# Will this change to a Trainium2 kernel pass its check?

The kernel runs 3 model parts in a row (bertb, ebf, cerebras) on the 8 cores of one Trainium2 chip. It is written with Tile and Bass and kept as a source tree under src/, which a build step joins into one file. The check builds it, runs it in the instruction-level simulator with the race detector on, and compares the outputs with a reference. The source before the change passes.

## The change

~~~diff
--- a/src/bertb/ffn.py
+++ b/src/bertb/ffn.py
@@ -96,20 +96,18 @@
             if h == 23 or (h % 6 == 5 and i == ORDER[1]):
                 op.then_inc(s.pe, 1)
     return n._replace(pe=n.pe + 29, act=n.act + 24)
-def norm_m(k, n):
+def norm_m(k, n, i, pe):
     nc, s, t = k.nc, k.s, k.t
+    m = TILES[i][1]
+    col = lambda c: t["stat"][0:m, 16 * i + c : 16 * i + c + 1]
+    ps, tmp = pair(k, 4 + 2 * i, m), t["tmp"][0:m, i, :]
     nc.vector.wait_ge(s.first["bcast"], 32)
-    for o, i in enumerate(ORDER):
-        m = TILES[i][1]
-        dve, pool = n.dve + 5 * o, n.pool + 2 * o
-        col = lambda c: t["stat"][0:m, 16 * i + c : 16 * i + c + 1]
-        ps, tmp = pair(k, 4 + 2 * i, m), t["tmp"][0:m, i, :]
-        nc.vector.wait_ge(s.pe, n.pe - 1 + o)
-        norm.stats(nc, s, dve, pool, ps, t["stat"], m, 16 * i, EPS, t["par"], shift=False)
-        nc.vector.wait_ge(s.dve, dve + 3)
-        nc.vector.scalar_tensor_tensor(halves(tmp), ps, col(norm.MEAN), halves(t["gm_bm"][0:m, 0, :]), ALU.subtract, ALU.mult).then_inc(s.dve, 1)
-        nc.vector.wait_ge(s.dve, dve + 4)
-        nc.vector.wait_ge(s.pool, pool + 2)
-        nc.vector.scalar_tensor_tensor(t["y0"][0:m, i, :], tmp, col(norm.RSTD), t["gm_bm"][0:m, 1, :], ALU.mult, ALU.add).then_inc(s.dve, 1)
-    return n._replace(dve=n.dve + 10, pool=n.pool + 4)
+    nc.vector.wait_ge(s.pe, pe)
+    norm.stats(nc, s, n.dve, n.pool, ps, t["stat"], m, 16 * i, EPS, t["par"], shift=False)
+    nc.vector.wait_ge(s.dve, n.dve + 3)
+    nc.vector.scalar_tensor_tensor(halves(tmp), ps, col(norm.MEAN), halves(t["gm_bm"][0:m, 0, :]), ALU.subtract, ALU.mult).then_inc(s.dve, 1)
+    nc.vector.wait_ge(s.dve, n.dve + 4)
+    nc.vector.wait_ge(s.pool, n.pool + 2)
+    nc.vector.scalar_tensor_tensor(t["y0"][0:m, i, :], tmp, col(norm.RSTD), t["gm_bm"][0:m, 1, :], ALU.mult, ALU.add).then_inc(s.dve, 1)
+    return n._replace(dve=n.dve + 5, pool=n.pool + 2)
 
--- a/src/ebf/attend.py
+++ b/src/ebf/attend.py
@@ -2,6 +2,7 @@
 from src.common import stream
 from src.common.mm import accumulate
 from src.common.types import ACT, ALU, AX
+from src.ebf import conv
 from src.ebf.config import HEAD, HEADS, LOC
 def rows_of(tensor, head):
     return tensor[64 * (head % 2) : 64 * (head % 2) + 64]
@@ -37,47 +38,69 @@
     ).then_inc(att["ex"], 1)
 def turn(k, n, h):
     nc, att, t = k.nc, k.s.att, k.t
+    copied = "rc" if h % 2 else "mx"
     nc.tensor.wait_ge(att["ex"], ATT["ex"] + h + 1)
     if h >= 2:
-        nc.tensor.wait_ge(att["mx"], ATT["mx"] + h - 1)
+        nc.tensor.wait_ge(att[copied], ATT[copied] + h // 2)
     for g in range(6):
         op = nc.tensor.transpose(k.arena.bank16(4 + h % 2, 128, 128, 128 * g), t["prob"][:, h % 2, 128 * g : 128 * g + 128], t["ident"][:])
     op.then_inc(att["st"], 1)
-    nc.vector.wait_ge(att["st"], ATT["st"] + h + 1)
+def copy(k, n, h):
+    engine = k.nc.scalar if h % 2 else k.nc.vector
+    att, t = k.s.att, k.t
+    engine.wait_ge(att["st"], ATT["st"] + h + 1)
     if h >= 2:
-        nc.vector.wait_ge(att["av"], ATT["av"] + h - 1)
-    nc.vector.tensor_copy(t["probT"][:, h % 2].rearrange("p g q -> p (g q)"), k.arena.bank16(4 + h % 2, 128, 768)).then_inc(att["mx"], 1)
+        engine.wait_ge(att["av"], ATT["av"] + h - 1)
+    dst, src = t["probT"][:, h % 2].rearrange("p g q -> p (g q)"), k.arena.bank16(4 + h % 2, 128, 768)
+    if h % 2:
+        k.nc.scalar.copy(dst, src).then_inc(att["rc"], 1)
+    else:
+        k.nc.vector.tensor_copy(dst, src).then_inc(att["mx"], 1)
 def product(k, n, h):
     nc, s, att, t = k.nc, k.s, k.s.att, k.t
     if h in (0, 6):
         nc.tensor.wait_ge(s.rx[f"val{h // 6}"], 16)
-    nc.tensor.wait_ge(att["mx"], ATT["mx"] + h + 1)
+    copied = "rc" if h % 2 else "mx"
+    nc.tensor.wait_ge(att[copied], ATT[copied] + h // 2 + 1)
     ps = k.arena.bank(6, 128, HEAD, HEAD * h)
     accumulate(nc, ps, [(t["probT"][:, h % 2, g, :], t["value_all"][:, g, HEAD * h : HEAD * h + HEAD]) for g in range(6)]).then_inc(att["av"], 1)
 def emit(k, n):
     nc, s, att, t = k.nc, k.s, k.s.att, k.t
-    nc.tensor.wait_ge(s.dve, n.dve)
     nc.tensor.wait_ge(s.act, n.act)
     nc.vector.memset(t["prob"][96:128], 0.0).then_inc(s.dve, 1)
     nc.scalar.wait_ge(s.dve, n.dve + 1)
+    nc.tensor.wait_ge(s.dve, n.dve + 1)
     score(k, n, 0)
     score(k, n, 1)
     exponential(k, n, 0)
     for h in range(HEADS):
         if h + 1 < HEADS:
             exponential(k, n, h + 1)
-        turn(k, n, h)
         if h + 2 < HEADS:
             score(k, n, h + 2)
+        if h == 1:
+            conv.taps(k, n.pe, n.dve + 1, 0, 7)
+        elif h == 3:
+            conv.taps(k, n.pe + 2, n.dve + 2, 1, 7)
+        elif h == 5:
+            conv.taps(k, n.pe + 3, n.dve + 3, 2, 7)
+        elif h == 7:
+            conv.project(k, n.pe + 4, n.dve + 4, 0, 7)
+        turn(k, n, h)
+        copy(k, n, h)
+        if h == 8:
+            nc.tensor.wait_ge(s.dve, n.dve + 7)
         if h:
             product(k, n, h - 1)
     product(k, n, HEADS - 1)
     sums = t["max_sum"][:, 12:24]
     nc.vector.wait_ge(att["ex"], ATT["ex"] + HEADS)
     nc.vector.reciprocal(sums, sums).then_inc(s.dve, 1)
-    nc.vector.wait_ge(s.dve, n.dve + 2)
+    nc.vector.wait_ge(s.dve, n.dve + 8)
     nc.vector.wait_ge(att["av"], ATT["av"] + HEADS)
     mix = k.arena.bank(6, LOC, 768).rearrange("p (h e) -> p h e", h=HEADS)
-    nc.vector.tensor_tensor(t["mixn"][0:LOC, :].rearrange("p (h e) -> p h e", h=HEADS), mix, sums.unsqueeze(2).broadcast_to([LOC, HEADS, HEAD]), ALU.mult).then_inc(s.dve, 1)
-    return n._replace(pe=n.pe + 2, dve=n.dve + 3)
+    each = sums.unsqueeze(2).broadcast_to([LOC, HEADS, HEAD])
+    nc.vector.tensor_tensor(t["mixn"][0:LOC, :].rearrange("p (h e) -> p h e", h=HEADS), mix, each, ALU.mult).then_inc(s.dve, 1)
+    conv.project(k, n.pe + 6, n.dve + 9, 1, 5)
+    return n._replace(pe=n.pe + 7, dve=n.dve + 12)
 
--- a/src/ebf/conv.py
+++ b/src/ebf/conv.py
@@ -1,46 +1,31 @@
 from src.common import stream
 from src.common.mm import accumulate, cols
-from src.common.types import ACT, ALU
+from src.common.types import ALU
 from src.common.vec import column
 from src.ebf.config import MID, NEAR, TAPS
-def taps(k, n):
+def taps(k, pe, dve, g, bank):
     nc, s, t = k.nc, k.s, k.t
-    nc.tensor.wait_ge(s.dve, n.dve)
-    nc.tensor.wait_ge(s.pool, n.pool)
-    nc.vector.wait_ge(s.act, n.act)
-    for g in range(3):
-        if g == 2:
-            nc.tensor.wait_ge(s.dve, n.dve + 1)
-        for c in range(4 * g, 4 * g + 4):
-            u = t["uT"][:, c, :].rearrange("p (g q) -> p g q", g=3)
-            ps = k.arena.bank(6 + g % 2, 128, MID, MID * (c % 4))
-            op = accumulate(nc, ps, [(t["dg7"][:, c, j, :], u[:, :, j : j + NEAR]) for j in range(TAPS)])
-        op.then_inc(s.pe, 1)
-        nc.vector.wait_ge(s.pe, n.pe + g + 1)
-        chunks = slice(4 * g, 4 * g + 4)
-        a = t["aT"][:, chunks, :].rearrange("p c (g q) -> p c g q", g=3)[:, :, :, 3:37]
-        conv = k.arena.bank(6 + g % 2, 128, 4 * MID).rearrange("p (c g q) -> p c g q", c=4, g=3)
-        nc.vector.tensor_tensor(t["gated"][:, chunks, :].rearrange("p c (g q) -> p c g q", g=3), a, conv, ALU.mult).then_inc(s.dve, 1)
-    return n._replace(pe=n.pe + 3, dve=n.dve + 3)
-def project(k, n):
+    nc.tensor.wait_ge(s.dve, dve)
+    for c in range(4 * g, 4 * g + 4):
+        u = t["uT"][:, c, :].rearrange("p (g q) -> p g q", g=3)
+        op = accumulate(nc, k.arena.bank(bank, 128, MID, MID * (c % 4)), [(t["dg7"][:, c, j, :], u[:, :, j : j + NEAR]) for j in range(TAPS)])
+    op.then_inc(s.pe, 1)
+    nc.vector.wait_ge(s.pe, pe + 1)
+    chunks = slice(4 * g, 4 * g + 4)
+    a = t["aT"][:, chunks, :].rearrange("p c (g q) -> p c g q", g=3)[:, :, :, 3:37]
+    conv = k.arena.bank(bank, 128, 4 * MID).rearrange("p (c g q) -> p c g q", c=4, g=3)
+    nc.vector.tensor_tensor(t["gated"][:, chunks, :].rearrange("p c (g q) -> p c g q", g=3), a, conv, ALU.mult).then_inc(s.dve, 1)
+def project(k, pe, dve, g, bank):
     nc, s, t = k.nc, k.s, k.t
     bias = cols(t["vec"], column("ebf_b_out"), 6)
+    nc.tensor.wait_ge(s.dve, dve)
     for b in range(2):
         stream.arrived(nc.tensor, s, k.u[f"ebf_out{b}"])
-    nc.tensor.wait_ge(s.dve, n.dve)
-    nc.tensor.wait_ge(s.act, n.act)
-    for m in range(6):
-        if m >= 4:
-            nc.tensor.wait_ge(s.act if m % 2 else s.dve, (n.act if m % 2 else n.dve) + m // 2 - 1)
-        ps = k.arena.bank(m % 4, 128, MID)
+    for m in range(3 * g, 3 * g + 3):
         w = lambda c: k.u[f"ebf_out{c // 6}"].tensor[:, c % 6, 128 * m : 128 * m + 128]
-        accumulate(nc, ps, [(w(c), t["gated"][:, c, :]) for c in range(12)]).then_inc(s.pe, 1)
-        dst = t["pairT"][:, 6 + m, :]
-        if m % 2:
-            nc.scalar.wait_ge(s.pe, n.pe + m + 1)
-            nc.scalar.activation(out=dst, in_=ps, func=ACT.Identity, bias=bias[m]).then_inc(s.act, 1)
-        else:
-            nc.vector.wait_ge(s.pe, n.pe + m + 1)
-            nc.vector.tensor_scalar(dst, ps, bias[m], None, ALU.add).then_inc(s.dve, 1)
-    return n._replace(pe=n.pe + 6, dve=n.dve + 3, act=n.act + 3)
+        op = accumulate(nc, k.arena.bank(bank, 128, MID, MID * (m % 3)), [(w(c), t["gated"][:, c, :]) for c in range(12)])
+    op.then_inc(s.pe, 1)
+    nc.vector.wait_ge(s.pe, pe + 1)
+    for m in range(3 * g, 3 * g + 3):
+        nc.vector.tensor_scalar(t["pairT"][:, 6 + m, :], k.arena.bank(bank, 128, MID, MID * (m % 3)), bias[m], None, ALU.add).then_inc(s.dve, 1)
 
--- a/src/ebf/gate.py
+++ b/src/ebf/gate.py
@@ -4,7 +4,7 @@
 from src.common.vec import column
 from src.ebf.config import CH, EPS, LOC
 ORDER = tuple(range(12, 24)) + tuple(range(12))
-SUM_AT = 18
+SUM_AT, VAR_AT = 13, 20
 def up(k, n):
     nc, s, t = k.nc, k.s, k.t
     bias = cols(t["vec"], column("ebf_b_in"), 24)
@@ -12,6 +12,8 @@
         if i == SUM_AT:
             sum_channels(k, n)
             center(k, n)
+        if i == VAR_AT:
+            variance(k, n)
         w = k.u[f"ebf_in{h // 6}"]
         if h % 6 == 0:
             stream.arrived(nc.tensor, s, w)
@@ -22,11 +24,12 @@
             nc.tensor.wait_ge(s.act, n.act)
         ps = k.arena.bank(i % 4, 128, LOC)
         accumulate(nc, ps, [(w.tensor[:, c, 128 * (h % 6) : 128 * (h % 6) + 128], t["hgT"][:, c, :]) for c in range(6)]).then_inc(s.pe, 1)
-        nc.scalar.wait_ge(s.pe, n.pe + i + 1 + (i >= SUM_AT))
+        nc.scalar.wait_ge(s.pe, n.pe + i + 1 + (i >= SUM_AT) + (i >= VAR_AT))
         dst = t["uT"][:, h - 12, :] if h >= 12 else t["aT"][:, h, :]
         nc.scalar.activation(out=dst, in_=ps, func=ACT.Gelu_apprx_tanh, bias=bias[h]).then_inc(s.act, 1)
-    scale(k, n)
-    return n._replace(pe=n.pe + 27, act=n.act + 24, dve=n.dve + 20, pool=n.pool + 1)
+    nc.tensor.wait_ge(s.dve, n.dve + 5)
+    accumulate(nc, k.arena.bank(4, 128, LOC), [(t["ones_f"][0:LOC, :], t["diag_g"][:])]).then_inc(s.pe, 1)
+    return n._replace(pe=n.pe + 27, act=n.act + 24, dve=n.dve + 5, pool=n.pool + 1)
 def sum_channels(k, n):
     k.nc.tensor.wait_ge(k.s.act, n.act + 12)
     ones = k.t["ones"][:, 0:128]
@@ -41,27 +44,31 @@
     nc.vector.tensor_tensor(t["cT"][:], t["uT"][:], everywhere(t["mean_g"][:]), ALU.subtract).then_inc(s.dve, 1)
     nc.vector.wait_ge(s.dve, n.dve + 2)
     nc.vector.tensor_tensor(t["sq"][:], t["cT"][:], t["cT"][:], ALU.mult).then_inc(s.dve, 1)
-def scale(k, n):
+def variance(k, n):
     nc, s, t = k.nc, k.s, k.t
     nc.tensor.wait_ge(s.dve, n.dve + 3)
     var = k.arena.bank(5, LOC, 1)
     accumulate(nc, var, [(t["sq"][:, c, :], t["ones"][:, 0:1]) for c in range(12)]).then_inc(s.pe, 1)
-    nc.vector.wait_ge(s.pe, n.pe + 26)
+    nc.vector.wait_ge(s.pe, n.pe + VAR_AT + 2)
     nc.vector.tensor_scalar(t["var_g"][:, 0:1], var, 1.0 / CH, EPS, ALU.mult, ALU.add).then_inc(s.dve, 1)
     nc.gpsimd.wait_ge(s.dve, n.dve + 4)
     nc.gpsimd.tensor_tensor(t["var_g"][:, 1:2], t["var_g"][:, 0:1], t["par"][0:LOC, 4:5], ALU.pow).then_inc(s.pool, 1)
     nc.vector.wait_ge(s.pool, n.pool + 1)
     nc.vector.tensor_scalar(t["diag_g"][:], t["ident"][0:LOC, 0:LOC], t["var_g"][:, 1:2], None, ALU.mult).then_inc(s.dve, 1)
-    nc.tensor.wait_ge(s.dve, n.dve + 5)
-    rstd = k.arena.bank(4, 128, LOC)
-    accumulate(nc, rstd, [(t["ones_f"][0:LOC, :], t["diag_g"][:])]).then_inc(s.pe, 1)
-    nc.vector.wait_ge(s.pe, n.pe + 27)
-    nc.vector.tensor_tensor(t["cT"][:], t["cT"][:], everywhere(rstd), ALU.mult).then_inc(s.dve, 1)
+def scale(k, n):
+    nc, s, t = k.nc, k.s, k.t
+    nc.vector.wait_ge(s.pe, n.pe)
+    nc.vector.tensor_tensor(t["cT"][:], t["cT"][:], everywhere(k.arena.bank(4, 128, LOC)), ALU.mult).then_inc(s.dve, 1)
     gain, bias = cols(t["vec"], column("ebf_g_s"), 12), cols(t["vec"], column("ebf_b_s"), 12)
-    nc.vector.wait_ge(s.dve, n.dve + 6)
-    for c in range(12):
+    nc.vector.wait_ge(s.dve, n.dve + 1)
+    nc.scalar.wait_ge(s.dve, n.dve + 1)
+    for c in range(7):
         nc.vector.tensor_scalar(t["uT"][:, c, :], t["cT"][:, c, :], gain[c], bias[c], ALU.mult, ALU.add).then_inc(s.dve, 1)
-    nc.vector.wait_ge(s.dve, n.dve + 18)
+    for c in range(7, 12):
+        nc.scalar.activation(out=t["uT"][:, c, :], in_=t["cT"][:, c, :], func=ACT.Identity, bias=bias[c], scale=gain[c]).then_inc(s.act, 1)
+    nc.vector.wait_ge(s.dve, n.dve + 8)
+    nc.vector.wait_ge(s.act, n.act + 5)
     for side, edge in ((2, slice(0, 4)), (3, slice(LOC - 4, LOC))):
         nc.vector.tensor_scalar(t["uT"][:, :, edge], t["uT"][:, :, edge], t["par"][:, side : side + 1], None, ALU.mult).then_inc(s.dve, 1)
+    return n._replace(dve=n.dve + 10, act=n.act + 5)
 
--- a/src/ebf/merge.py
+++ b/src/ebf/merge.py
@@ -8,7 +8,7 @@
     nc, s, t = k.nc, k.s, k.t
     w = k.u["ebf_o"]
     bias = cols(t["vec"], column("ebf_b_o"), 6)
-    nc.tensor.wait_ge(s.dve, n.dve)
+    nc.tensor.wait_ge(s.dve, n.dve - 3)
     for c in range(6):
         op = nc.tensor.transpose(k.arena.bank16(c // 3, 128, LOC, LOC * (c % 3)), t["mixn"][0:LOC, 128 * c : 128 * c + 128], t["ident"][0:LOC, 0:LOC])
         if c % 3 == 2:
--- a/src/ebf/norm_in.py
+++ b/src/ebf/norm_in.py
@@ -5,10 +5,10 @@
 def emit(k, n):
     nc, s, t = k.nc, k.s, k.t
     x = t["y0"][0:LOC, 1, :]
-    nc.vector.wait_ge(s.dve, n.dve - 5)
-    norm.stats(nc, s, n.dve, n.pool, halves(x), t["stat"], LOC, 0, EPS, t["par"])
+    nc.vector.wait_ge(s.dve, n.dve)
+    norm.stats(nc, s, n.dve, n.pool, halves(x), t["stat"], LOC, 16, EPS, t["par"])
     nc.scalar.wait_ge(s.pool, n.pool + 3)
-    norm.normalize(nc, s, t["xhat"][:], x, t["stat"], LOC, 0)
+    norm.normalize(nc, s, t["xhat"][:], x, t["stat"], LOC, 16)
     nc.tensor.wait_ge(s.act, n.act + 1)
     transpose.to_psum(nc, s, k.arena, t["xhat"], t["ident"], LOC, (0, 1))
     nc.vector.wait_ge(s.pe, n.pe + 1)
--- a/src/ebf/plan.py
+++ b/src/ebf/plan.py
@@ -7,12 +7,10 @@
 PE_NORM = before.PE_END
 PE_KEYS = PE_NORM + 2
 PE_VALUES = PE_KEYS + 6
-PE_QUERIES = PE_VALUES + 2
-PE_GATE = PE_QUERIES + 6
-PE_CONV = PE_GATE + 27
-PE_GATE_OUT = PE_CONV + 3
-PE_ATTEND = PE_GATE_OUT + 6
-PE_PROJECT = PE_ATTEND + 2
+PE_GATE = PE_VALUES + 2
+PE_QUERIES = PE_GATE + 27
+PE_ATTEND = PE_QUERIES + 6
+PE_PROJECT = PE_ATTEND + 7
 PE_MERGE = PE_PROJECT + 8
 PE_NORM_M = PE_MERGE + 4
 PE_UP = PE_NORM_M + 2
@@ -68,17 +66,17 @@
     rows = lambda name, r0, r1: ins[f"ebf_w_{name}"][r0:r1, :].rearrange("(k p) n -> p k n", p=128)
     out = [
         Unit("ebf_k", [128, 6, D], by_chunks(w("k", 0, D), 3), PE_VALUES),
-        Unit("ebf_v", [128, 6, D], by_chunks(w("v", 0, D), 3), PE_QUERIES),
-        Unit("ebf_q", [128, 6, D], by_chunks(w("q", 0, D), 3), PE_GATE),
+        Unit("ebf_v", [128, 6, D], by_chunks(w("v", 0, D), 3), PE_GATE),
     ]
-    for b, done in ((2, 6), (3, 12), (0, 18), (1, 25)):
+    for b, done in ((2, 6), (3, 12), (0, 19), (1, 26)):
         out.append(Unit(f"ebf_in{b}", [128, 6, D], by_chunks(w("in", D * b, D * b + D), 3), PE_GATE + done))
-    for b in range(2):
-        out.append(Unit(f"ebf_out{b}", [128, 6, D], by_chunks(rows("out", D * b, D * b + D), 3), PE_ATTEND))
+    out.append(Unit("ebf_q", [128, 6, D], by_chunks(w("q", 0, D), 3), PE_ATTEND))
     for b in range(2):
         window = lambda q: bass.AP(pbpad, pid * -32 + (736 - 256 * (2 - q) + 6 * b * PB), [[1, 40], [PB, 6], [1, D]])
         parts = [(slice(40 * q, 40 * q + 40), window(q)) for q in range(3)]
-        out.append(Unit(f"ebf_bias{b}", [LOC, 6, D], parts[0:2], PE_ATTEND + b + 1, parts[2]))
+        out.append(Unit(f"ebf_bias{b}", [LOC, 6, D], parts[0:2], PE_ATTEND + 2 + 4 * b, parts[2]))
+    for b in range(2):
+        out.append(Unit(f"ebf_out{b}", [128, 6, D], by_chunks(rows("out", D * b, D * b + D), 3), PE_PROJECT))
     out.append(Unit("ebf_o", [128, 6, D], by_chunks(w("o", 0, D), 3), PE_MERGE))
     for b in range(2):
         out.append(Unit(f"ebf_merge{b}", [128, 6, D], by_chunks(rows("merge", D * b, D * b + D), 3), PE_NORM_M))
--- a/src/ebf/project.py
+++ b/src/ebf/project.py
@@ -32,14 +32,14 @@
     nc.vector.tensor_copy(t["ha_own"][:].rearrange("p c (g q) -> p c g q", g=3), t["haT"][:].rearrange("p c (g q) -> p c g q", g=3)[:, :, :, 4:36]).then_inc(s.dve, 1)
     nc.tensor.wait_ge(s.dve, n.dve + 1)
     for b in range(2):
-        ps = pair(k.arena, 4, OWN)[:, b]
+        ps = pair(k.arena, 6, OWN)[:, b]
         part = slice(384 * b, 384 * b + 384)
         accumulate(nc, ps, [(t["ones"][0:1, 0:OWN], t["rows1"][0:1, B_V + 384 * b : B_V + 384 * b + 384])], stop=False)
         accumulate(nc, ps, [(t["ha_own"][:, c, :], w.tensor[:, c, part]) for c in range(6)], start=False).then_inc(s.pe, 1)
     nc.vector.wait_ge(s.pe, n.pe + 1)
-    nc.vector.tensor_copy(t["value_own"][:, 0:384], pair(k.arena, 4, OWN)[:, 0]).then_inc(s.dve, 1)
+    nc.vector.tensor_copy(t["value_own"][:, 0:384], pair(k.arena, 6, OWN)[:, 0]).then_inc(s.dve, 1)
     nc.scalar.wait_ge(s.pe, n.pe + 2)
-    nc.scalar.copy(t["value_own"][:, 384:], pair(k.arena, 4, OWN)[:, 1]).then_inc(s.act, 1)
+    nc.scalar.copy(t["value_own"][:, 384:], pair(k.arena, 6, OWN)[:, 1]).then_inc(s.act, 1)
     return n._replace(pe=n.pe + 2, dve=n.dve + 2, act=n.act + 1)
 def send(k, n):
     nc, s, t = k.nc, k.s, k.t
@@ -62,10 +62,10 @@
     bias = cols(t["vec"], column("ebf_b_q"), 6)
     for m in range(6):
         if m >= 2:
-            nc.tensor.wait_ge(s.dve, n.dve + m - 1)
+            nc.tensor.wait_ge(s.act, n.act + m - 1)
         ps = k.arena.bank(6 + m % 2, 128, LOC)
         accumulate(nc, ps, [(w.tensor[:, c, 128 * m : 128 * m + 128], t["haT"][:, c, :]) for c in range(6)]).then_inc(s.pe, 1)
-        nc.vector.wait_ge(s.pe, n.pe + m + 1)
-        nc.vector.tensor_scalar(t["qT"][:, m, :], ps, bias[m], 0.125, ALU.add, ALU.mult).then_inc(s.dve, 1)
-    return n._replace(pe=n.pe + 6, dve=n.dve + 6)
+        nc.scalar.wait_ge(s.pe, n.pe + m + 1)
+        nc.scalar.activation(out=t["qT"][:, m, :], in_=ps, func=ACT.Identity, bias=bias[m], scale=0.125).then_inc(s.act, 1)
+    return n._replace(pe=n.pe + 6, act=n.act + 6)
 
--- a/src/ebf/taps.py
+++ b/src/ebf/taps.py
@@ -4,8 +4,10 @@
 def gate(k, n):
     k.nc.gpsimd.wait_ge(k.s.dve, n.dve)
     k.nc.gpsimd.wait_ge(k.s.pool, n.pool)
+    b_q = k.t["vec"][:, column("ebf_b_q") : column("ebf_b_q") + 6]
+    k.nc.gpsimd.tensor_scalar(b_q, b_q, 0.125, None, ALU.mult).then_inc(k.s.pool, 1)
     diagonals(k, "dg7", column("ebf_taps"), 7)
-    return n._replace(pool=n.pool + 12)
+    return n._replace(pool=n.pool + 13)
 def merge(k, n):
     mid = k.t["vec"][:, column("ebf_merge_taps") + 12 : column("ebf_merge_taps") + 24]
     k.nc.gpsimd.tensor_scalar(mid, mid, 1.0, None, ALU.add).then_inc(k.s.pool, 1)
--- a/src/schedule.py
+++ b/src/schedule.py
@@ -13,7 +13,7 @@
 from src.common.kernel import Kernel
 from src.common.types import BF16, Counts
 from src.ebf import attend as ebf_attend
-from src.ebf import conv, gate, hand, merge, mlp, norm_in, taps
+from src.ebf import gate, hand, merge, mlp, norm_in, taps
 from src.ebf import load as ebf_load
 from src.ebf import output as ebf_output
 from src.ebf import plan as ebf_plan
@@ -63,28 +63,27 @@
     n = ffn.project(k, n)
     nc.sync.wait_ge(s.pe, n.pe)
     ebf_load.rows(k)
-    stream.load(nc, s, [u for u in k.u.values() if bertb_plan.PE_OUT < u.after <= ebf_plan.PE_CONV])
+    stream.load(nc, s, [u for u in k.u.values() if bertb_plan.PE_OUT < u.after <= ebf_plan.PE_ATTEND])
     n = ffn.norm_a(k, n)
     before_up = n
     ffn.up(k, n)
     n = ffn.down(k, before_up)
-    n = ffn.norm_m(k, n)
-    n = taps.select(k, n)
-    return n
+    n = ffn.norm_m(k, n, 1, bertb_plan.PE_END - 1)
+    return taps.select(k, n)
 def ebf(k, n, pid):
     n = norm_in.emit(k, n)
     n = ebf_project.keys(k, n)
     n = ebf_project.values(k, n)
     ebf_project.send(k, n)
+    n = ffn.norm_m(k, n, 0, bertb_plan.PE_END)
     output.send(k, n)
+    n = gate.up(k, n)
+    n = gate.scale(k, n)
     n = ebf_project.queries(k, n)
-    n = gate.up(k, n)
-    n = conv.taps(k, n)
+    n = ebf_attend.emit(k, n)
     k.nc.sync.wait_ge(k.s.dve, n.dve)
     cer_load.rows(k, pid)
-    stream.load(k.nc, k.s, [u for u in k.u.values() if u.after > ebf_plan.PE_CONV])
-    n = conv.project(k, n)
-    n = ebf_attend.emit(k, n)
+    stream.load(k.nc, k.s, [u for u in k.u.values() if u.after > ebf_plan.PE_ATTEND])
     n = merge.project(k, n)
     n = merge.emit(k, n)
     n = mlp.norm_m(k, n)
~~~

## Review

This look opens src/ebf/plan.py: where are the tensors placed, which share arena bytes, and until which counts do the units live?

~~~text
$ cat -n src/ebf/plan.py | sed -n '1,80p'
1	from concourse import bass
2	from src.bertb import plan as before
3	from src.common import arena as A
4	from src.common.stream import Unit, by_chunks
5	from src.common.types import BF16, F32
6	from src.ebf.config import D, LOC, MID, OWN
7	PE_NORM = before.PE_END
8	PE_KEYS = PE_NORM + 2
9	PE_VALUES = PE_KEYS + 6
10	PE_QUERIES = PE_VALUES + 2
11	PE_GATE = PE_QUERIES + 6
12	PE_CONV = PE_GATE + 27
13	PE_GATE_OUT = PE_CONV + 3
14	PE_ATTEND = PE_GATE_OUT + 6
15	PE_PROJECT = PE_ATTEND + 2
16	PE_MERGE = PE_PROJECT + 8
17	PE_NORM_M = PE_MERGE + 4
18	PE_UP = PE_NORM_M + 2
19	PE_DOWN = PE_UP + 12
20	PE_HAND = PE_DOWN + 1
21	PE_END = PE_HAND + 1
22	B_V, B_MERGE, B_DOWN = 0, 768, 1536
23	PB = 1552
24	def tensors(arena):
25	    diagonals = A.table(arena, A.DIAG, A.WORK, [("dg7", [128, 12, 7, 128], BF16, 0), ("dg3", [128, 12, 3, 128], BF16, 21504)])
26	    return diagonals | A.table(
27	        arena, A.WORK, A.END,
28	        [
29	            ("rows1", [1, 2304], BF16, 0),
30	            ("mixn", [128, D], BF16, 4608),
31	            ("mixT1", [128, 6, LOC], BF16, 6144),
32	            ("aT", [128, 12, LOC], BF16, 9632),
33	            ("uT", [128, 12, LOC], BF16, 12512),
34	            ("cT", [128, 12, LOC], BF16, 15392),
35	            ("sq", [128, 12, LOC], BF16, 18272),
36	            ("mean_g", [128, LOC], F32, 21152),
37	            ("var_g", [LOC, 2], F32, 21632),
38	            ("diag_g", [LOC, LOC], F32, 27840),
39	            ("gated", [128, 12, MID], BF16, 22112),
40	            ("pairT", [128, 12, MID], BF16, 24576),
41	            ("mT", [128, 12, OWN], BF16, 15392),
42	            ("ones_f", [128, 128], F32, 27328),
43	            ("prob", [128, 2, D], BF16, 29344),
44	            ("probT", [128, 2, 6, 128], BF16, 32416),
45	            ("key_all", [128, 8, 6, OWN], BF16, 35648),
46	            ("value_all", [128, 6, D], BF16, 44864),
47	            ("xhat", [LOC, D], BF16, 54080),
48	            ("haT", [128, 6, LOC], BF16, 55616),
49	            ("hgT", [128, 6, LOC], BF16, 57056),
50	            ("key_own", [128, 6, OWN], BF16, 58496),
51	            ("value_own", [OWN, D], BF16, 59648),
52	            ("qT", [128, 6, LOC], BF16, 61184),
53	            ("x2", [OWN, D], BF16, 62720),
54	            ("xhat2", [OWN, D], BF16, 64256),
55	            ("h2T", [128, 6, OWN], BF16, 65792),
56	            ("hid1T", [128, 12, OWN], BF16, 66944),
57	            ("y1", [OWN, D], BF16, 61184),
58	            ("hand_all", [128, 8, 6, 32], BF16, 69248),
59	            ("max_sum", [LOC, 24], F32, 27232),
60	            ("sel", [LOC, OWN], BF16, 27040),
61	            ("ha_own", [128, 6, OWN], BF16, 66944),
62	            ("xhat3", [32, D], BF16, 54080),
63	            ("hand_own", [128, 6, 32], BF16, 58496),
64	        ],
65	    )
66	def units(ins, pbpad, pid):
67	    w = lambda name, c0, c1: ins[f"ebf_w_{name}"][:, c0:c1].rearrange("(k p) n -> p k n", p=128)
68	    rows = lambda name, r0, r1: ins[f"ebf_w_{name}"][r0:r1, :].rearrange("(k p) n -> p k n", p=128)
69	    out = [
70	        Unit("ebf_k", [128, 6, D], by_chunks(w("k", 0, D), 3), PE_VALUES),
71	        Unit("ebf_v", [128, 6, D], by_chunks(w("v", 0, D), 3), PE_QUERIES),
72	        Unit("ebf_q", [128, 6, D], by_chunks(w("q", 0, D), 3), PE_GATE),
73	    ]
74	    for b, done in ((2, 6), (3, 12), (0, 18), (1, 25)):
75	        out.append(Unit(f"ebf_in{b}", [128, 6, D], by_chunks(w("in", D * b, D * b + D), 3), PE_GATE + done))
76	    for b in range(2):
77	        out.append(Unit(f"ebf_out{b}", [128, 6, D], by_chunks(rows("out", D * b, D * b + D), 3), PE_ATTEND))
78	    for b in range(2):
79	        window = lambda q: bass.AP(pbpad, pid * -32 + (736 - 256 * (2 - q) + 6 * b * PB), [[1, 40], [PB, 6], [1, D]])
80	        parts = [(slice(40 * q, 40 * q + 40), window(q)) for q in range(3)]
~~~

src/ebf/plan.py lines 24 to 65 place the ebf tiles by offset, dg7 and dg3 from A.DIAG and the others from A.WORK, and lines 7 to 21 give the PE counts from which the unit ends are formed. This look opens src/bertb/plan.py: where do tmp, gm_bm and y0, which the delayed half of norm_m uses, lie relative to the ebf tiles?

~~~text
$ cat -n src/bertb/plan.py | sed -n '1,57p'
1	from concourse import bass
2	from src.bertb.config import D, HALF, LOC, T
3	from src.common import arena as A
4	from src.common.stream import Unit, by_chunks
5	from src.common.types import BF16, F32
6	PAD = T + 8
7	def tensors(arena):
8	    first = [
9	        ("xs", [128, 10, D], BF16, 0),
10	        ("xT", [128, 6, PAD], BF16, 15360),
11	        ("wkqv", [128, 3, 6, 192], BF16, 30816),
12	        ("ka", [128, T], BF16, 42336),
13	        ("kb", [128, T], BF16, 44896),
14	        ("qa", [128, T], BF16, 47456),
15	        ("qbn", [64, PAD], BF16, 50016),
16	        ("qb", [128, 8 * HALF], BF16, 52608),
17	        ("vab", [128, 10, 2, 128], BF16, 54080),
18	        ("recv", [128, 8, LOC], BF16, 59200),
19	        ("rows0", [1, 2112], BF16, 62144),
20	        ("own", [120, 2, D], BF16, 67136),
21	        ("gm_bm", [120, 2, D], BF16, 70208),
22	        ("pm", [128, 8], F32, 73280),
23	        ("nm", [128, 16], BF16, 73312),
24	        ("y0", [120, 2, D], BF16, 73568),
25	    ]
26	    over_xs = [
27	        ("pt", [128, 4, 512], BF16, 0),
28	        ("mixa", [64, PAD], BF16, 4096),
29	        ("send", [128, 8, LOC], BF16, 6688),
30	        ("rinv", [64, 512], F32, 9632),
31	        ("kept", [64, 2, 480], F32, 11680),
32	    ]
33	    ffn = [
34	        ("zhat", [120, 2, D], BF16, 15360),
35	        ("x1T", [128, 6, LOC], BF16, 18432),
36	        ("hidT", [128, 24, LOC], BF16, 20640),
37	        ("tmp", [120, 2, D], F32, 29472),
38	    ]
39	    return A.table(arena, A.WORK, A.END, first + over_xs + ffn)
40	PE_PROJECT, PE_VEC, PE_ATTEND, PE_OUT, PE_NORM, PE_UP, PE_DOWN, PE_END = 0, 16, 19, 22, 24, 28, 52, 57
41	ATT = {"sc": 32, "mx": 32, "nm": 16, "rw": 16, "rc": 5, "st": 50, "ex": 50, "av": 50, "mv": 5}
42	B_KQV, B_O, B_DOWN = 0, 576, 1344
43	def units(ins):
44	    wo, up, down = ins["bertb_w_o"], ins["bertb_w_up"], ins["bertb_w_down"]
45	    lo, hi = slice(0, 64), slice(64, 128)
46	    out = []
47	    for h in range(2):
48	        a = bass.AP(wo, 128 * h * D, [[D, 64], [192 * D, 4], [1, D]])
49	        b = bass.AP(wo, 64 * D, [[D, 64], [192 * D, 4], [1, D]])
50	        out.append(Unit(f"bertb_wo{h}", [128, 4, D], [(lo, a), (hi, b)], PE_NORM))
51	    for b in range(4):
52	        src = up[:, 768 * b : 768 * b + 768].rearrange("(k p) n -> p k n", p=128)
53	        out.append(Unit(f"bertb_up{b}", [128, 6, 768], by_chunks(src, 3), PE_UP + 6 * b + 6))
54	    for b in range(4):
55	        src = down[768 * b : 768 * b + 768, :].rearrange("(k p) n -> p k n", p=128)
56	        out.append(Unit(f"bertb_down{b}", [128, 6, D], by_chunks(src, 3), PE_DOWN + b + 1 + b // 3))
57	    return out
~~~

Placement printed: sel at 27040, ones_f at 27328 and var_g at 21632 in ebf/plan.py lie inside hidT, 20640 in bertb/plan.py; tmp at 29472 overlaps prob. This look opens src/common/arena.py: which bytes are WORK, DIAG and END, and how do bank and bank16 map numbers and offsets to PSUM?

~~~text
$ cat -n src/common/arena.py | sed -n '1,33p'
1	from src.common.types import BF16, F32, U8
2	BASE = 16512
3	SLOT = 9216
4	N_SLOT = 11
5	CONST = BASE + N_SLOT * SLOT
6	CONST_BYTES = 4096
7	DIAG = CONST + CONST_BYTES
8	DIAG_BYTES = 30720
9	WORK = DIAG + DIAG_BYTES
10	END = 229344
11	BANK = 512
12	class Arena:
13	    def __init__(self, nc, stack):
14	        self.nc = nc
15	        stack.enter_context(nc.sbuf_tensor("slab", [128, END - BASE], U8))
16	        self.psum = nc.alloc_psum_tensor("psum", [128, 8 * BANK], F32)
17	        self.psum16 = self.psum[:].bitcast(BF16)
18	    def place(self, name, shape, dtype, offset):
19	        assert BASE <= offset and offset % 32 == 0, (name, offset)
20	        return self.nc.alloc_sbuf_tensor_at(name, shape, dtype, offset=offset)
21	    def bank(self, b, rows, cols, lo=0, row0=0):
22	        return self.psum[row0 : row0 + rows, b * BANK + lo : b * BANK + lo + cols]
23	    def bank16(self, b, rows, cols, lo=0):
24	        return self.psum16[0:rows, 2 * b * BANK + lo : 2 * b * BANK + lo + cols]
25	def table(arena, base, limit, rows):
26	    out = {}
27	    for name, shape, dtype, offset in rows:
28	        size = 4 if dtype == F32 else 2
29	        for n in shape[1:]:
30	            size *= n
31	        assert base + offset + size <= limit, (name, base + offset + size, limit)
32	        out[name] = arena.place(name, shape, dtype, base + offset)
33	    return out
~~~

This look opens src/ebf/project.py: which PSUM banks and counts do keys, values, send and queries use, and which engines write and read them?

~~~text
$ cat -n src/ebf/project.py | sed -n '1,70p'
1	from src.common import exchange, stream
2	from src.common.mm import accumulate, cols, pair
3	from src.common.types import ACT, ALU
4	from src.common.vec import column
5	from src.ebf.config import D, LOC, OWN, own
6	from src.ebf.plan import B_V
7	def keys(k, n):
8	    nc, s, t = k.nc, k.s, k.t
9	    w = k.u["ebf_k"]
10	    stream.arrived(nc.tensor, s, w)
11	    nc.tensor.wait_ge(s.dve, n.dve - 3)
12	    nc.tensor.wait_ge(s.act, n.act - 3)
13	    bias = cols(t["vec"], column("ebf_b_k"), 6)
14	    for m in range(6):
15	        if m >= 2:
16	            nc.tensor.wait_ge(s.act if m % 2 else s.dve, (n.act if m % 2 else n.dve) + m // 2)
17	        ps = k.arena.bank(2 + m % 2, 128, LOC)
18	        accumulate(nc, ps, [(w.tensor[:, c, 128 * m : 128 * m + 128], t["haT"][:, c, :]) for c in range(6)]).then_inc(s.pe, 1)
19	        dst = t["key_own"][:, m, :].rearrange("p (g q) -> p g q", g=3)
20	        if m % 2:
21	            nc.scalar.wait_ge(s.pe, n.pe + m + 1)
22	            nc.scalar.activation(out=dst, in_=own(ps), func=ACT.Identity, bias=bias[m]).then_inc(s.act, 1)
23	        else:
24	            nc.vector.wait_ge(s.pe, n.pe + m + 1)
25	            nc.vector.tensor_scalar(dst, own(ps), bias[m], None, ALU.add).then_inc(s.dve, 1)
26	    return n._replace(pe=n.pe + 6, dve=n.dve + 3, act=n.act + 3)
27	def values(k, n):
28	    nc, s, t = k.nc, k.s, k.t
29	    w = k.u["ebf_v"]
30	    stream.arrived(nc.tensor, s, w)
31	    nc.tensor.wait_ge(s.first["row1"], 48)
32	    nc.vector.tensor_copy(t["ha_own"][:].rearrange("p c (g q) -> p c g q", g=3), t["haT"][:].rearrange("p c (g q) -> p c g q", g=3)[:, :, :, 4:36]).then_inc(s.dve, 1)
33	    nc.tensor.wait_ge(s.dve, n.dve + 1)
34	    for b in range(2):
35	        ps = pair(k.arena, 4, OWN)[:, b]
36	        part = slice(384 * b, 384 * b + 384)
37	        accumulate(nc, ps, [(t["ones"][0:1, 0:OWN], t["rows1"][0:1, B_V + 384 * b : B_V + 384 * b + 384])], stop=False)
38	        accumulate(nc, ps, [(t["ha_own"][:, c, :], w.tensor[:, c, part]) for c in range(6)], start=False).then_inc(s.pe, 1)
39	    nc.vector.wait_ge(s.pe, n.pe + 1)
40	    nc.vector.tensor_copy(t["value_own"][:, 0:384], pair(k.arena, 4, OWN)[:, 0]).then_inc(s.dve, 1)
41	    nc.scalar.wait_ge(s.pe, n.pe + 2)
42	    nc.scalar.copy(t["value_own"][:, 384:], pair(k.arena, 4, OWN)[:, 1]).then_inc(s.act, 1)
43	    return n._replace(pe=n.pe + 2, dve=n.dve + 2, act=n.act + 1)
44	def send(k, n):
45	    nc, s, t = k.nc, k.s, k.t
46	    nc.gpsimd.wait_ge(s.tx, 16)
47	    for i in range(2):
48	        nc.gpsimd.wait_ge(s.dve, n.dve - 3 + i)
49	        nc.gpsimd.wait_ge(s.act, n.act - 3 + 2 * i)
50	        part = slice(3 * i, 3 * i + 3)
51	        to, mine = t["key_all"][:, :, part].rearrange("p r m q -> p r (m q)"), t["key_own"][:, part].rearrange("p m q -> p (m q)")
52	        exchange.gather(k, to, mine, f"key{i}", "R p f -> S p R f")
53	    nc.gpsimd.wait_ge(s.dve, n.dve)
54	    nc.gpsimd.wait_ge(s.act, n.act)
55	    for i in range(2):
56	        part = slice(384 * i, 384 * i + 384)
57	        exchange.gather(k, t["value_all"][:, :, part], t["value_own"][:, part], f"val{i}", "R (g i) f -> S (R i) g f", g=6)
58	def queries(k, n):
59	    nc, s, t = k.nc, k.s, k.t
60	    w = k.u["ebf_q"]
61	    stream.arrived(nc.tensor, s, w)
62	    bias = cols(t["vec"], column("ebf_b_q"), 6)
63	    for m in range(6):
64	        if m >= 2:
65	            nc.tensor.wait_ge(s.dve, n.dve + m - 1)
66	        ps = k.arena.bank(6 + m % 2, 128, LOC)
67	        accumulate(nc, ps, [(w.tensor[:, c, 128 * m : 128 * m + 128], t["haT"][:, c, :]) for c in range(6)]).then_inc(s.pe, 1)
68	        nc.vector.wait_ge(s.pe, n.pe + m + 1)
69	        nc.vector.tensor_scalar(t["qT"][:, m, :], ps, bias[m], 0.125, ALU.add, ALU.mult).then_inc(s.dve, 1)
70	    return n._replace(pe=n.pe + 6, dve=n.dve + 6)
~~~

This look opens src/ebf/attend.py: which banks do score, exponential, turn and product use, and which semaphores order them?

~~~text
$ cat -n src/ebf/attend.py | sed -n '1,80p'
1	from src.bertb.plan import ATT
2	from src.common import stream
3	from src.common.mm import accumulate
4	from src.common.types import ACT, ALU, AX
5	from src.ebf.config import HEAD, HEADS, LOC
6	def rows_of(tensor, head):
7	    return tensor[64 * (head % 2) : 64 * (head % 2) + 64]
8	def score(k, n, h):
9	    nc, s, att, t = k.nc, k.s, k.s.att, k.t
10	    bias = k.u[f"ebf_bias{h // 6}"]
11	    if h % 6 == 0:
12	        stream.arrived(nc.tensor, s, bias)
13	    if h >= 2:
14	        nc.tensor.wait_ge(att["ex"], ATT["ex"] + h - 1)
15	    ps = k.arena.bank(2 * (h % 2), LOC, 768)
16	    for g in range(3):
17	        window = bias.tensor[:, h % 6, 256 * g : 256 * g + 256].rearrange("p (r a i) -> p a r i", r=8, a=2)
18	        op = accumulate(nc, ps[:, 256 * g : 256 * g + 256], [(t["flip"][0:LOC, :], window)], start=g != 1, stop=False)
19	    if h % 6 == 5:
20	        op.then_inc(s.pe, 1)
21	    if h in (0, 6):
22	        nc.tensor.wait_ge(s.rx[f"key{h // 6}"], 16)
23	    for g in range(3):
24	        keys = rows_of(t["key_all"], h)[:, :, h // 2, 32 * g : 32 * g + 32].rearrange("p r (a i) -> p a r i", a=2)
25	        op = accumulate(nc, ps[:, 256 * g : 256 * g + 256], [(rows_of(t["qT"], h)[:, h // 2, :], keys)], start=False, stop=g != 0)
26	    op.then_inc(att["sc"], 1)
27	    nc.vector.wait_ge(att["sc"], ATT["sc"] + h + 1)
28	    nc.vector.tensor_reduce(t["max_sum"][:, h : h + 1], ps, AX.X, ALU.max, negate=True).then_inc(att["nm"], 1)
29	def exponential(k, n, h):
30	    nc, att, t = k.nc, k.s.att, k.t
31	    nc.scalar.wait_ge(att["nm"], ATT["nm"] + h + 1)
32	    if h >= 2:
33	        nc.scalar.wait_ge(att["st"], ATT["st"] + h - 1)
34	    nc.scalar.activation(
35	        out=t["prob"][0:LOC, h % 2, :], in_=k.arena.bank(2 * (h % 2), LOC, 768), func=ACT.Exp, bias=t["max_sum"][:, h : h + 1],
36	        accum_out=t["max_sum"][:, 12 + h : 13 + h],
37	    ).then_inc(att["ex"], 1)
38	def turn(k, n, h):
39	    nc, att, t = k.nc, k.s.att, k.t
40	    nc.tensor.wait_ge(att["ex"], ATT["ex"] + h + 1)
41	    if h >= 2:
42	        nc.tensor.wait_ge(att["mx"], ATT["mx"] + h - 1)
43	    for g in range(6):
44	        op = nc.tensor.transpose(k.arena.bank16(4 + h % 2, 128, 128, 128 * g), t["prob"][:, h % 2, 128 * g : 128 * g + 128], t["ident"][:])
45	    op.then_inc(att["st"], 1)
46	    nc.vector.wait_ge(att["st"], ATT["st"] + h + 1)
47	    if h >= 2:
48	        nc.vector.wait_ge(att["av"], ATT["av"] + h - 1)
49	    nc.vector.tensor_copy(t["probT"][:, h % 2].rearrange("p g q -> p (g q)"), k.arena.bank16(4 + h % 2, 128, 768)).then_inc(att["mx"], 1)
50	def product(k, n, h):
51	    nc, s, att, t = k.nc, k.s, k.s.att, k.t
52	    if h in (0, 6):
53	        nc.tensor.wait_ge(s.rx[f"val{h // 6}"], 16)
54	    nc.tensor.wait_ge(att["mx"], ATT["mx"] + h + 1)
55	    ps = k.arena.bank(6, 128, HEAD, HEAD * h)
56	    accumulate(nc, ps, [(t["probT"][:, h % 2, g, :], t["value_all"][:, g, HEAD * h : HEAD * h + HEAD]) for g in range(6)]).then_inc(att["av"], 1)
57	def emit(k, n):
58	    nc, s, att, t = k.nc, k.s, k.s.att, k.t
59	    nc.tensor.wait_ge(s.dve, n.dve)
60	    nc.tensor.wait_ge(s.act, n.act)
61	    nc.vector.memset(t["prob"][96:128], 0.0).then_inc(s.dve, 1)
62	    nc.scalar.wait_ge(s.dve, n.dve + 1)
63	    score(k, n, 0)
64	    score(k, n, 1)
65	    exponential(k, n, 0)
66	    for h in range(HEADS):
67	        if h + 1 < HEADS:
68	            exponential(k, n, h + 1)
69	        turn(k, n, h)
70	        if h + 2 < HEADS:
71	            score(k, n, h + 2)
72	        if h:
73	            product(k, n, h - 1)
74	    product(k, n, HEADS - 1)
75	    sums = t["max_sum"][:, 12:24]
76	    nc.vector.wait_ge(att["ex"], ATT["ex"] + HEADS)
77	    nc.vector.reciprocal(sums, sums).then_inc(s.dve, 1)
78	    nc.vector.wait_ge(s.dve, n.dve + 2)
79	    nc.vector.wait_ge(att["av"], ATT["av"] + HEADS)
80	    mix = k.arena.bank(6, LOC, 768).rearrange("p (h e) -> p h e", h=HEADS)
~~~

This look opens src/ebf/gate.py: which PSUM banks and semaphore counts do up, sum_channels, center and scale use before the change?

~~~text
$ cat -n src/ebf/gate.py | sed -n '1,66p'
1	from src.common import stream
2	from src.common.mm import accumulate, cols
3	from src.common.types import ACT, ALU
4	from src.common.vec import column
5	from src.ebf.config import CH, EPS, LOC
6	ORDER = tuple(range(12, 24)) + tuple(range(12))
7	SUM_AT = 18
8	def up(k, n):
9	    nc, s, t = k.nc, k.s, k.t
10	    bias = cols(t["vec"], column("ebf_b_in"), 24)
11	    for i, h in enumerate(ORDER):
12	        if i == SUM_AT:
13	            sum_channels(k, n)
14	            center(k, n)
15	        w = k.u[f"ebf_in{h // 6}"]
16	        if h % 6 == 0:
17	            stream.arrived(nc.tensor, s, w)
18	        if i >= 4:
19	            nc.tensor.wait_ge(s.act, n.act + i - 3)
20	        else:
21	            nc.tensor.wait_ge(s.dve, n.dve)
22	            nc.tensor.wait_ge(s.act, n.act)
23	        ps = k.arena.bank(i % 4, 128, LOC)
24	        accumulate(nc, ps, [(w.tensor[:, c, 128 * (h % 6) : 128 * (h % 6) + 128], t["hgT"][:, c, :]) for c in range(6)]).then_inc(s.pe, 1)
25	        nc.scalar.wait_ge(s.pe, n.pe + i + 1 + (i >= SUM_AT))
26	        dst = t["uT"][:, h - 12, :] if h >= 12 else t["aT"][:, h, :]
27	        nc.scalar.activation(out=dst, in_=ps, func=ACT.Gelu_apprx_tanh, bias=bias[h]).then_inc(s.act, 1)
28	    scale(k, n)
29	    return n._replace(pe=n.pe + 27, act=n.act + 24, dve=n.dve + 20, pool=n.pool + 1)
30	def sum_channels(k, n):
31	    k.nc.tensor.wait_ge(k.s.act, n.act + 12)
32	    ones = k.t["ones"][:, 0:128]
33	    accumulate(k.nc, k.arena.bank(4, 128, LOC), [(ones, k.t["uT"][:, c, :]) for c in range(12)]).then_inc(k.s.pe, 1)
34	def everywhere(stat):
35	    return stat.unsqueeze(1).broadcast_to([128, 12, LOC])
36	def center(k, n):
37	    nc, s, t = k.nc, k.s, k.t
38	    nc.vector.wait_ge(s.pe, n.pe + SUM_AT + 1)
39	    nc.vector.tensor_scalar(t["mean_g"][:], k.arena.bank(4, 128, LOC), 1.0 / CH, None, ALU.mult).then_inc(s.dve, 1)
40	    nc.vector.wait_ge(s.dve, n.dve + 1)
41	    nc.vector.tensor_tensor(t["cT"][:], t["uT"][:], everywhere(t["mean_g"][:]), ALU.subtract).then_inc(s.dve, 1)
42	    nc.vector.wait_ge(s.dve, n.dve + 2)
43	    nc.vector.tensor_tensor(t["sq"][:], t["cT"][:], t["cT"][:], ALU.mult).then_inc(s.dve, 1)
44	def scale(k, n):
45	    nc, s, t = k.nc, k.s, k.t
46	    nc.tensor.wait_ge(s.dve, n.dve + 3)
47	    var = k.arena.bank(5, LOC, 1)
48	    accumulate(nc, var, [(t["sq"][:, c, :], t["ones"][:, 0:1]) for c in range(12)]).then_inc(s.pe, 1)
49	    nc.vector.wait_ge(s.pe, n.pe + 26)
50	    nc.vector.tensor_scalar(t["var_g"][:, 0:1], var, 1.0 / CH, EPS, ALU.mult, ALU.add).then_inc(s.dve, 1)
51	    nc.gpsimd.wait_ge(s.dve, n.dve + 4)
52	    nc.gpsimd.tensor_tensor(t["var_g"][:, 1:2], t["var_g"][:, 0:1], t["par"][0:LOC, 4:5], ALU.pow).then_inc(s.pool, 1)
53	    nc.vector.wait_ge(s.pool, n.pool + 1)
54	    nc.vector.tensor_scalar(t["diag_g"][:], t["ident"][0:LOC, 0:LOC], t["var_g"][:, 1:2], None, ALU.mult).then_inc(s.dve, 1)
55	    nc.tensor.wait_ge(s.dve, n.dve + 5)
56	    rstd = k.arena.bank(4, 128, LOC)
57	    accumulate(nc, rstd, [(t["ones_f"][0:LOC, :], t["diag_g"][:])]).then_inc(s.pe, 1)
58	    nc.vector.wait_ge(s.pe, n.pe + 27)
59	    nc.vector.tensor_tensor(t["cT"][:], t["cT"][:], everywhere(rstd), ALU.mult).then_inc(s.dve, 1)
60	    gain, bias = cols(t["vec"], column("ebf_g_s"), 12), cols(t["vec"], column("ebf_b_s"), 12)
61	    nc.vector.wait_ge(s.dve, n.dve + 6)
62	    for c in range(12):
63	        nc.vector.tensor_scalar(t["uT"][:, c, :], t["cT"][:, c, :], gain[c], bias[c], ALU.mult, ALU.add).then_inc(s.dve, 1)
64	    nc.vector.wait_ge(s.dve, n.dve + 18)
65	    for side, edge in ((2, slice(0, 4)), (3, slice(LOC - 4, LOC))):
66	        nc.vector.tensor_scalar(t["uT"][:, :, edge], t["uT"][:, :, edge], t["par"][:, side : side + 1], None, ALU.mult).then_inc(s.dve, 1)
~~~

Open hazards: an early write over hidT, banks 4 to 7, semaphore counts. This look asks what ffn.down still reads after its second-last count, and the old norm_m waits.

~~~text
$ cat -n src/bertb/ffn.py | sed -n '75,114p'
75	def down(k, n):
76	    nc, s, t = k.nc, k.s, k.t
77	    for i in ORDER:
78	        first, m = TILES[i]
79	        for b in range(2):
80	            ps = pair(k, 4 + 2 * i, m)[:, b]
81	            nc.tensor.matmul(ps, t["ones"][0:1, 0:m], t["rows0"][0:1, B_DOWN + 384 * b : B_DOWN + 384 * b + 384], start=True, stop=False)
82	            for c in range(3):
83	                x1 = t["x1T"][:, 3 * b + c, first : first + m]
84	                nc.tensor.matmul(ps[:, 128 * c : 128 * c + 128], x1, t["ident"][:], start=False, stop=False)
85	    for h in range(24):
86	        w = k.u[f"bertb_down{h // 6}"]
87	        if h % 6 == 0:
88	            stream.arrived(nc.tensor, s, w)
89	        nc.tensor.wait_ge(s.act, n.act + h + 1)
90	        for i in ORDER:
91	            first, m = TILES[i]
92	            for b in range(2):
93	                op = nc.tensor.matmul(
94	                    pair(k, 4 + 2 * i, m)[:, b], t["hidT"][:, h, first : first + m], w.tensor[:, h % 6, 384 * b : 384 * b + 384], start=False, stop=h == 23
95	                )
96	            if h == 23 or (h % 6 == 5 and i == ORDER[1]):
97	                op.then_inc(s.pe, 1)
98	    return n._replace(pe=n.pe + 29, act=n.act + 24)
99	def norm_m(k, n):
100	    nc, s, t = k.nc, k.s, k.t
101	    nc.vector.wait_ge(s.first["bcast"], 32)
102	    for o, i in enumerate(ORDER):
103	        m = TILES[i][1]
104	        dve, pool = n.dve + 5 * o, n.pool + 2 * o
105	        col = lambda c: t["stat"][0:m, 16 * i + c : 16 * i + c + 1]
106	        ps, tmp = pair(k, 4 + 2 * i, m), t["tmp"][0:m, i, :]
107	        nc.vector.wait_ge(s.pe, n.pe - 1 + o)
108	        norm.stats(nc, s, dve, pool, ps, t["stat"], m, 16 * i, EPS, t["par"], shift=False)
109	        nc.vector.wait_ge(s.dve, dve + 3)
110	        nc.vector.scalar_tensor_tensor(halves(tmp), ps, col(norm.MEAN), halves(t["gm_bm"][0:m, 0, :]), ALU.subtract, ALU.mult).then_inc(s.dve, 1)
111	        nc.vector.wait_ge(s.dve, dve + 4)
112	        nc.vector.wait_ge(s.pool, pool + 2)
113	        nc.vector.scalar_tensor_tensor(t["y0"][0:m, i, :], tmp, col(norm.RSTD), t["gm_bm"][0:m, 1, :], ALU.mult, ALU.add).then_inc(s.dve, 1)
114	    return n._replace(dve=n.dve + 10, pool=n.pool + 4)
~~~

Only hidT chunk 23, bytes 20640+23*368=29104 to 29472 if LOC is 184, is still read after PE_END-1; sel at 27040 and ones_f at 27328 lie below. This look opens src/ebf/taps.py: which engine writes sel and ones_f in select, behind which waits, and what does diagonals in gate and merge write?

~~~text
$ cat -n src/ebf/taps.py | sed -n '1,24p'
1	from src.common.types import ALU
2	from src.common.vec import column
3	from src.ebf.config import LOC, own
4	def gate(k, n):
5	    k.nc.gpsimd.wait_ge(k.s.dve, n.dve)
6	    k.nc.gpsimd.wait_ge(k.s.pool, n.pool)
7	    diagonals(k, "dg7", column("ebf_taps"), 7)
8	    return n._replace(pool=n.pool + 12)
9	def merge(k, n):
10	    mid = k.t["vec"][:, column("ebf_merge_taps") + 12 : column("ebf_merge_taps") + 24]
11	    k.nc.gpsimd.tensor_scalar(mid, mid, 1.0, None, ALU.add).then_inc(k.s.pool, 1)
12	    k.nc.gpsimd.wait_ge(k.s.pool, n.pool + 1)
13	    diagonals(k, "dg3", column("ebf_merge_taps"), 3)
14	    return n._replace(pool=n.pool + 13)
15	def select(k, n):
16	    k.nc.gpsimd.memset(k.t["ones_f"][:], 1.0).then_inc(k.s.pool, 1)
17	    k.nc.gpsimd.tensor_copy(k.t["sel"][:].rearrange("p (g q) -> p g q", g=3), own(k.t["ident"][0:LOC, 0:LOC])).then_inc(k.s.pool, 1)
18	    return n._replace(pool=n.pool + 2)
19	def diagonals(k, out, first, taps):
20	    t, shape = k.t, [128, taps, 128]
21	    for c in range(12):
22	        tap = t["vec"][:, first + c : first + c + 12 * (taps - 1) + 1 : 12]
23	        eye = t["ident"][:].unsqueeze(1).broadcast_to(shape)
24	        k.nc.gpsimd.tensor_tensor(t[out][:, c], eye, tap.unsqueeze(2).broadcast_to(shape), ALU.mult).then_inc(k.s.pool, 1)
~~~

A new hazard: hand_all, 69248 plus 3072, overlaps gm_bm at 70208, now read after keys are sent. How does exchange.py order remote writes across cores?

~~~text
$ cat -n src/common/exchange.py | sed -n '1,29p'
1	from concourse import replica_groups as groups
2	N_CORE = 8
3	ARRIVED = 16
4	def scatter(k, out, in_, sem, pattern):
5	    k.nc.gpsimd.remote_dma_broadcast_einops(out, in_, remote_sem=k.s.rx[sem], local_sem=k.s.tx, rearrange=pattern)
6	def gather(k, out, in_, sem, pattern, **sizes):
7	    k.nc.gpsimd.remote_dma_broadcast_einops(out, in_, remote_sem=k.s.rx[sem], local_sem=k.s.tx, repeat=pattern, sizes=sizes or None)
8	def arms(k):
9	    for arm in k.nc.gpsimd.switch_core_id(n=128):
10	        rank = arm.logical % N_CORE
11	        phys = groups.logical_to_physical_core_id(arm.logical - rank)
12	        to = type(arm.pa).from_phys(phys)
13	        mask = groups.get_dma_mask_from_physical(arm.pa.phys, phys)
14	        def send(out, in_, sem):
15	            k.nc.gpsimd.remote_dma(
16	                out_ap=out, in_ap=in_, remote_sem=k.s.rx[sem], local_sem=k.s.sent, pid=to.pnc, routing_id=to.rid, dma_engine_mask=mask
17	            )
18	        yield rank, send
19	def collect(k, sem, count):
20	    for arm in k.nc.gpsimd.switch_core_id(n=128):
21	        if arm.logical % N_CORE == 0:
22	            k.nc.gpsimd.wait_ge(k.s.rx[sem], count * sum(engines(r) for r in range(N_CORE)))
23	    k.nc.gpsimd.nop().then_inc(k.s.done, 1)
24	def leave(k, broadcasts, sends):
25	    for arm in k.nc.gpsimd.switch_core_id(n=128):
26	        k.nc.gpsimd.wait_ge(k.s.sent, engines(arm.logical % N_CORE) * sends)
27	    k.nc.gpsimd.wait_ge(k.s.tx, ARRIVED * broadcasts)
28	def engines(rank):
29	    return 16 if rank < 4 else 8
~~~

This look opens src/ebf/hand.py: what must a sender have seen before it writes hand_all on another core, whose bytes now still serve gm_bm in the delayed norm?

~~~text
$ cat -n src/ebf/hand.py | sed -n '1,24p'
1	from src.common import exchange, norm
2	from src.common.mm import halves
3	from src.ebf.config import EPS
4	def emit(k, n):
5	    nc, s, t = k.nc, k.s, k.t
6	    m, x = 32, t["y1"][0:32, :]
7	    nc.gpsimd.wait_ge(s.tx, 80)
8	    nc.gpsimd.wait_ge(s.dve, n.dve)
9	    nc.gpsimd.wait_ge(s.act, n.act)
10	    exchange.gather(k, k.dram["y1_all"][:, :], x, "seg2", "R p f -> S (R p) f")
11	    nc.vector.wait_ge(s.dve, n.dve)
12	    nc.vector.wait_ge(s.act, n.act)
13	    norm.stats(nc, s, n.dve, n.pool, halves(x), t["stat"], m, 0, EPS, t["par"])
14	    nc.scalar.wait_ge(s.pool, n.pool + 3)
15	    norm.normalize(nc, s, t["xhat3"][:], x, t["stat"], m, 0)
16	    nc.tensor.wait_ge(s.act, n.act + 1)
17	    for c in range(6):
18	        op = nc.tensor.transpose(k.arena.bank16(0, 128, m, m * c), t["xhat3"][:, 128 * c : 128 * c + 128], t["ident"][0:m, 0:m])
19	    op.then_inc(s.pe, 1)
20	    nc.vector.wait_ge(s.pe, n.pe + 1)
21	    nc.vector.tensor_copy(t["hand_own"][:].rearrange("p c q -> p (c q)"), k.arena.bank16(0, 128, 6 * m)).then_inc(s.dve, 1)
22	    nc.gpsimd.wait_ge(s.dve, n.dve + 4)
23	    exchange.gather(k, t["hand_all"][:].rearrange("p r c q -> p r (c q)"), t["hand_own"][:].rearrange("p c q -> p (c q)"), "hand", "R p f -> S p R f")
24	    return n._replace(dve=n.dve + 4, pool=n.pool + 3, act=n.act + 1, pe=n.pe + 1)
~~~

The DVE waits order tmp, banks 4 to 7 and ones_f. Open: hand.py line 23 lets another core write hand_all, while gm_bm under it is read after keys and values are sent. This look opens src/common/vec.py: which engine writes the ebf_b_q columns of vec, and is that write covered by the DVE count that taps.gate waits for before it scales them in place?

~~~text
$ cat -n src/common/vec.py | sed -n '1,33p'
1	from concourse import bass
2	COLUMNS = [
3	    ("bertb_b_up", 24), ("ebf_g_a", 6), ("ebf_b_a", 6), ("ebf_g_g", 6), ("ebf_b_g", 6), ("ebf_b_q", 6), ("ebf_b_k", 6),
4	    ("ebf_b_in", 24), ("ebf_b_o", 6), ("ebf_b_out", 6), ("bertb_g_a", 6), ("bertb_b_a", 6), ("ebf_g_m", 6), ("ebf_b_m", 6), (None, 8),
5	    ("ebf_g_s", 12), ("ebf_b_s", 12), ("ebf_taps", 84), ("ebf_b_mup", 12), (None, 8),
6	    ("ebf_merge_taps", 36), ("cerebras_g_a", 12), ("cerebras_b_a", 12), ("cerebras_g_m", 12), ("cerebras_b_m", 12),
7	    ("cerebras_b_q", 2), ("cerebras_b_k", 2), ("cerebras_b_up", 6), (None, 34),
8	]
9	BY_CORE = ("cerebras_b_q", "cerebras_b_k")
10	N_DMA = sum(name is not None for name, _ in COLUMNS) - len(BY_CORE)
11	def column(name):
12	    c = 0
13	    for other, n in COLUMNS:
14	        if other == name:
15	            return c
16	        c += n
17	    raise KeyError(name)
18	def load(nc, s, ins, rows):
19	    nc.sync.wait_ge(s.dve, 1)
20	    for name, n in COLUMNS:
21	        if name and name not in BY_CORE:
22	            c = column(name)
23	            nc.sync.dma_start(out=rows[c % 128 : c % 128 + n, c // 128, :], in_=bass.AP(ins[name], 0, [[128, n], [1, 128]])).then_inc(
24	                s.first["vec"], 16
25	            )
26	def transpose(nc, s, n, arena, rows, ident, vec, bank):
27	    nc.tensor.wait_ge(s.first["vec"], 16 * N_DMA)
28	    nc.tensor.wait_ge(s.first["vec2"], 64)
29	    for i in range(3):
30	        nc.tensor.transpose(arena.bank16(bank, 128, 128, 128 * i), rows[:, i, :], ident[:]).then_inc(s.pe, 1)
31	    nc.vector.wait_ge(s.pe, n.pe + 3)
32	    nc.vector.tensor_copy(vec[:], arena.bank16(bank, 128, 384)).then_inc(s.dve, 1)
33	    return n._replace(pe=n.pe + 3, dve=n.dve + 1)
~~~

vec.py line 32 copies all of vec on DVE, so b_q is covered. The local waits close on the lines read; the cross-core reuse of gm_bm by hand_all has no closing line.

## Verdict

1. The change delays norm_m tile 0 until after ebf_project.send, moves the gate before queries, puts the conv inside attention and copies odd heads on ACT.
2. hidT: at PE_END-1 only chunk 23 is still to be read (ffn.py 85 to 97), at 29104 to 29472 if LOC is 184. sel (27040) and ones_f (27328) lie below it. Closed.
3. PSUM: values moves to banks 6 and 7, so banks 4 and 5 keep tile 0 until gate.up waits for n.dve. Conv holds bank 7 until n.dve+7, before product 8. Project 1 takes bank 5 after product 11 has waited for rc. Closed.
4. Counts: gate gives 14, 22 and 27 on pe; attention gives 7 on pe and 12 on dve; mx and rc each count h//2. The unit ends match. No cycle was found.
5. dg7 reaches PE, and b_q reaches ACT, through pool, then DVE; vec.py 32 writes vec on DVE. Closed.
6. Main risk: hand_all, 69248 plus 3072, covers gm_bm from 70208. Before, DVE read gm_bm ahead of the key sends, so a remote hand write came later through key and val. Now tile 0 reads gm_bm after the key and value sends, and hand.py 7 to 23 waits for local counts alone. Nothing read orders another core's write after that read. The detector likely reports this as a data race; its exact rule was not printed and stays open.

Forecast: data race.

## The check

~~~text
tile_stack_bertb_ebf_cerebras.py: 41 modules, 1874 lines
E   concourse.bass_interp.WorkerRaceCondition: Worker process crashed during simulation: 1 (exit code 1), 3 (exit code 1), 4 (exit code 1), 5 (exit code 1), 6 (exit code 1), 7 (exit code 1), 8 (exit code 1)
E   Worker 1 raised bass_rust.RaceCondition: Multi-core race on timed_kernel/hand_all_160: prior op issued by core 0, current op issued by core 6 (detected on core 0)
E   WRITE(timed_kernel/hand_all_160) without proper synchronization with prior op READ(timed_kernel/gm_bm_116) which is core 0 DVE instruction #129, but this WRITE is only synchronized with core 0 DVE instructions through #125.
E   Prior Instruction I-1992 : DVE TensorScalarPtr wait:S[dve]>=72 out=[dt.float32@timed_kernel/tmp_128_set:[[1536, 64], [1, 768]]] in=[dt.float32@psum_set+2048:[[4096, 64], [512, 2], [1, 384]], dt.float32@timed_kernel/stat_103_set+12:[[32, 64], [1, 1]], dt.bfloat16@timed_kernel/gm_bm_116_set:[[1536, 64], [1, 768]]] op0=AluOpType.subtract reverse0=False op1=AluOpType.mult reverse1=False apply_transpose=False is_tensor_scalar_addr=False is_scalar_tensor_tensor=True is_tensor_tensor_scan=False negate_second_output=False  update:S[dve]++1 layer=timed_kernel
E   Current Instruction I-3918 :  PL RemoteDMABroadcastHostgenTriggerAnt wait:S[dve]>=120 out=[dt.bfloat16@timed_kernel/hand_all_160_set:[[1536, 128], [1, 1536]]] in=[dt.bfloat16@timed_kernel/hand_own_165_set:[[192, 128], [1, 192]]] contiguous_bytes=384 remote_sem=149 remote_sem_name=rx_hand local_sem_update=SyncUpdate(sync_type='semaphore', id=158, ant_name='tx', update_mode='sem-add-imm', update_value=16, update_reg=None) src_stride_d=0 src_stride_i=262144 src_stride_j=0 dst_stride_s=384 dst_stride_i=262144 dst_stride_j=0 dim_i=128 dim_j=1 dst_shared=False cce=0 cce_dtype=0 replica_group_size=8 port_peer_only=False  layer=timed_kernel
E   Prior READ AP: PhysicalAccessPattern(ap=[[1536, 64], [1, 768]], offset=0, dtype=dt.bfloat16, dynamic_ap_info=None, memref='timed_kernel/gm_bm_116', memsetref='timed_kernel/gm_bm_116_set', shape_register=None, bass_ap=None)
E   Current WRITE AP: PhysicalAccessPattern(ap=[[1536, 128], [1, 192]], offset=1152, dtype=dt.bfloat16, dynamic_ap_info=None, memref='timed_kernel/hand_all_160', memsetref='timed_kernel/hand_all_160_set', shape_register=None, bass_ap=None)
E   Shadow view of prior READ:1180
E   Shadow view of current WRITE:2222
E   Prior Instruction Traceback:
E     File "test_sim_stack_bertb_ebf_cerebras.py", line 1161, in test_tile_stack_bertb_ebf_cerebras
E       _rtest()
E     File "test_sim_stack_bertb_ebf_cerebras.py", line 867, in test_tile_stack_bertb_ebf_cerebras
E       _ret = tile_stack_bertb_ebf_cerebras_kernel(tc, ins, outs)
E     File "src/main.py:15, in tile_stack_bertb_ebf_cerebras_kernel
E       schedule__run(tc, ins, outs)
E     File "src/schedule.py:36, in schedule__run
E       n = schedule__ebf(k, n, pid)
E     File "src/schedule.py:78, in schedule__ebf
E       n = bertb_ffn__norm_m(k, n, 0, bertb_plan__PE_END)
E     File "src/bertb/ffn.py:108, in bertb_ffn__norm_m
E       nc.vector.scalar_tensor_tensor(bertb_ffn__halves(tmp), ps, col(common_norm__MEAN), bertb_ffn__halves(t["gm_bm"][0:m, 0, :]), common_types__ALU.subtract, common_types__ALU.mult).then_inc(s.dve, 1)
E   Current Instruction Traceback:
E     File "test_sim_stack_bertb_ebf_cerebras.py", line 1161, in test_tile_stack_bertb_ebf_cerebras
E       _rtest()
E     File "test_sim_stack_bertb_ebf_cerebras.py", line 867, in test_tile_stack_bertb_ebf_cerebras
E       _ret = tile_stack_bertb_ebf_cerebras_kernel(tc, ins, outs)
E     File "src/main.py:15, in tile_stack_bertb_ebf_cerebras_kernel
E       schedule__run(tc, ins, outs)
E     File "src/schedule.py:36, in schedule__run
E       n = schedule__ebf(k, n, pid)
E     File "src/schedule.py:93, in schedule__ebf
E       n = ebf_hand__emit(k, n)
E     File "src/ebf/hand.py:23, in ebf_hand__emit
E       common_exchange__gather(k, t["hand_all"][:].rearrange("p r c q -> p r (c q)"), t["hand_own"][:].rearrange("p c q -> p (c q)"), "hand", "R p f -> S p R f")
E     File "src/common/exchange.py:7, in common_exchange__gather
E       k.nc.gpsimd.remote_dma_broadcast_einops(out, in_, remote_sem=k.s.rx[sem], local_sem=k.s.tx, repeat=pattern, sizes=sizes or None)
E     File "concourse/bass.py", line 830, in remote_dma_broadcast_einops
E   (The other workers' errors are in this exception's `raised`, and on stderr.)
1 failed
~~~

## Finding the cause

The run reports the race at hand_all: core 6 writes at hand.py line 23, ordered with core 0's DVE only through instruction 125, while instruction 129 at ffn.py line 108 reads gm_bm. This look asks which cerebras tiles in src/cerebras/plan.py lie near hand_all, before gm_bm, own and hand_all are placed apart.

~~~text
$ cat -n src/cerebras/plan.py | sed -n '1,60p'
1	from concourse import bass
2	from src.common import arena as A
3	from src.common.stream import Unit, by_chunks
4	from src.common.types import BF16, F32
5	from src.cerebras.config import COLS, D, HID, T
6	from src.ebf import plan as before
7	PE_PROJECT = before.PE_END
8	PE_ATTEND = PE_PROJECT + 6
9	PE_OUT = PE_ATTEND + 9
10	PE_NORM = PE_OUT + 2
11	PE_UP = PE_NORM + 4
12	PE_DOWN = PE_UP + 6
13	PE_SUM = PE_DOWN + 8
14	PE_END = PE_SUM + 1
15	B_V, B_O, B_DOWN = 0, 256, 448
16	def tensors(arena):
17	    return A.table(
18	        arena, A.WORK, A.END,
19	        [
20	            ("hT", [128, 12, T], BF16, 0),
21	            ("rows2", [1, 640], BF16, 9632),
22	            ("kc", [128, 2, T], BF16, 10912),
23	            ("qa2", [128, T], BF16, 11936),
24	            ("qb_raw", [128, T], BF16, 12448),
25	            ("qb2", [128, 128], BF16, 12960),
26	            ("vc", [128, 2, T], BF16, 13216),
27	            ("mask", [128, 3, T], BF16, 28320),
28	            ("prob2", [128, 3, T], BF16, 14240),
29	            ("prob2T", [128, 3, 2, 128], BF16, 15776),
30	            ("mix_own", [128, 384], BF16, 17312),
31	            ("xs2", [128, 2, COLS], BF16, 18080),
32	            ("row_own", [128, 2, COLS], BF16, 18848),
33	            ("stat_own", [128, 2, 6], F32, 19616),
34	            ("soft", [128, 8], F32, 19680),
35	            ("mix_all", [128, 8, 384], BF16, 19712),
36	            ("row_all", [128, 8, 2, COLS], BF16, 25856),
37	            ("stat_all", [128, 8, 2, 6], F32, 32000),
38	            ("xhat4", [128, 2, D], BF16, 32416),
39	            ("h4T", [128, 12, T], BF16, 38560),
40	            ("hid4T", [128, 6, T], BF16, 44704),
41	            ("part", [128, 2, D], BF16, 47776),
42	            ("sum_all", [128, 8, 2 * COLS], BF16, 53920),
43	            ("y2", [128, 2, COLS], BF16, 60064),
44	        ],
45	    )
46	def units(ins, pid):
47	    heads = slice(None)
48	    out = []
49	    for i, name in enumerate("kqv"):
50	        w = ins[f"cerebras_w_{name}"]
51	        a = w[:, bass.ds(pid % 2 * 256, 128)].rearrange("(k p) n -> p k n", p=128)
52	        b = w[:, 128:256].rearrange("(k p) n -> p k n", p=128)
53	        out.append(Unit(f"cerebras_{name}", [128, 12, 256], [((heads, heads, slice(0, 128)), a), ((heads, heads, slice(128, 256)), b)], PE_PROJECT + 2 * i + 2))
54	    rows = lambda name: ins[f"cerebras_w_{name}"][:, :].rearrange("(k p) n -> p k n", p=128)
55	    out.append(Unit("cerebras_o", [128, 12, COLS], by_chunks(rows("o"), 6), PE_NORM))
56	    for b in range(2):
57	        out.append(Unit(f"cerebras_up{b}", [128, 6, HID], by_chunks(rows("up")[:, 6 * b : 6 * b + 6], 3), PE_DOWN))
58	    for b in range(2):
59	        out.append(Unit(f"cerebras_down{b}", [128, 6, 768], by_chunks(rows("down")[:, :, 768 * b : 768 * b + 768], 3), PE_DOWN + 4 * b + 4))
60	    return out
~~~

This look lists the lines in src that name ha_own, own, gm_bm, hand_all, rows0, hid1T, h2T, xhat2 or x2 in quotes: who writes and who reads the bytes from 62144 to 73280?

~~~text
$ grep -rnE '"(ha_own|own|gm_bm|hand_all|rows0|hid1T|h2T|xhat2|x2)"' src
src/ebf/hand.py:23:    exchange.gather(k, t["hand_all"][:].rearrange("p r c q -> p r (c q)"), t["hand_own"][:].rearrange("p c q -> p (c q)"), "hand", "R p f -> S p R f")
src/ebf/mlp.py:13:    norm.normalize(nc, s, halves(t["xhat2"][:]), x, t["stat"], OWN, 0)
src/ebf/mlp.py:14:    nc.scalar.copy(halves(t["x2"][:]), x).then_inc(s.act, 1)
src/ebf/mlp.py:16:    transpose.to_psum(nc, s, k.arena, t["xhat2"], t["ident"], OWN, (0, 1))
src/ebf/mlp.py:17:    outs = [t["h2T"][:, c, :] for c in range(6)]
src/ebf/mlp.py:36:        accumulate(nc, ps, [(w.tensor[:, c, 128 * (h % 6) : 128 * (h % 6) + 128], t["h2T"][:, c, :]) for c in range(6)]).then_inc(s.pe, 1)
src/ebf/mlp.py:38:        nc.scalar.activation(out=t["hid1T"][:, h, :], in_=ps, func=ACT.Silu, bias=bias[h]).then_inc(s.act, 1)
src/ebf/mlp.py:45:        accumulate(nc, ps, [(t["ident"][0:OWN, 0:OWN], t["x2"][:, part])], stop=False)
src/ebf/mlp.py:53:            op = accumulate(nc, pair(k.arena, 6, OWN)[:, b], [(t["hid1T"][:, h, :], w.tensor[:, h % 6, 384 * b : 384 * b + 384])], start=False, stop=h == 11)
src/ebf/project.py:32:    nc.vector.tensor_copy(t["ha_own"][:].rearrange("p c (g q) -> p c g q", g=3), t["haT"][:].rearrange("p c (g q) -> p c g q", g=3)[:, :, :, 4:36]).then_inc(s.dve, 1)
src/ebf/project.py:38:        accumulate(nc, ps, [(t["ha_own"][:, c, :], w.tensor[:, c, part]) for c in range(6)], start=False).then_inc(s.pe, 1)
src/ebf/plan.py:51:            ("x2", [OWN, D], BF16, 62720),
src/ebf/plan.py:52:            ("xhat2", [OWN, D], BF16, 64256),
src/ebf/plan.py:53:            ("h2T", [128, 6, OWN], BF16, 65792),
src/ebf/plan.py:54:            ("hid1T", [128, 12, OWN], BF16, 66944),
src/ebf/plan.py:56:            ("hand_all", [128, 8, 6, 32], BF16, 69248),
src/ebf/plan.py:59:            ("ha_own", [128, 6, OWN], BF16, 66944),
src/common/sems.py:17:FIRST = ("pid", "wk", "wq", "wv", "x0", "x1", "x2", "x3", "x4", "vec", "row", "rows0", "xpad", "own", "bcast", "pbpad", "row1", "row2", "vec2", "xs2", "ebf_bias0", "ebf_bias1")
src/cerebras/project.py:13:        src = t["hand_all"][:, :, c % 6, :]
src/bertb/project.py:22:    rows = k.t["rows0"][0:1, B_KQV : B_KQV + 576].rearrange("p (i c) -> p i c", i=3)
src/bertb/project.py:65:        bias = t["rows0"][0:1, B_KQV + 192 * j : B_KQV + 192 * j + 128]
src/bertb/project.py:90:        op = accumulate(nc, ps, [(t["ones"][0:1, 0:128], t["rows0"][0:1, B_KQV + 384 : B_KQV + 512])], start=False)
src/bertb/plan.py:19:        ("rows0", [1, 2112], BF16, 62144),
src/bertb/plan.py:20:        ("own", [120, 2, D], BF16, 67136),
src/bertb/plan.py:21:        ("gm_bm", [120, 2, D], BF16, 70208),
src/bertb/ffn.py:14:    nc.tensor.wait_ge(s.first["own"], 64)
src/bertb/ffn.py:15:    nc.tensor.wait_ge(s.first["rows0"], 32)
src/bertb/ffn.py:21:            nc.tensor.matmul(ps, t["ident"][0:m, 0:m], t["own"][0:m, i, 384 * b : 384 * b + 384], start=True, stop=False)
src/bertb/ffn.py:22:            nc.tensor.matmul(ps, t["ones"][0:1, 0:m], t["rows0"][0:1, B_O + 384 * b : B_O + 384 * b + 384], start=False, stop=False)
src/bertb/ffn.py:81:            nc.tensor.matmul(ps, t["ones"][0:1, 0:m], t["rows0"][0:1, B_DOWN + 384 * b : B_DOWN + 384 * b + 384], start=True, stop=False)
src/bertb/ffn.py:108:    nc.vector.scalar_tensor_tensor(halves(tmp), ps, col(norm.MEAN), halves(t["gm_bm"][0:m, 0, :]), ALU.subtract, ALU.mult).then_inc(s.dve, 1)
src/bertb/ffn.py:111:    nc.vector.scalar_tensor_tensor(t["y0"][0:m, i, :], tmp, col(norm.RSTD), t["gm_bm"][0:m, 1, :], ALU.mult, ALU.add).then_inc(s.dve, 1)
src/bertb/load.py:5:    nc, s, rows = k.nc, k.s, k.t["rows0"]
src/bertb/load.py:19:        nc.sync.dma_start(out=k.t["rows0"][0:1, col : col + D], in_=bass.AP(k.ins[name], 0, [[D, 1], [1, D]])).then_inc(s.first["rows0"], 16)
src/bertb/load.py:21:        nc.sync.dma_start(out=k.t["gm_bm"][:, i, :], in_=bass.AP(k.ins[name], 0, [[0, 120], [1, D]])).then_inc(s.first["bcast"], 16)
src/bertb/load.py:23:    nc, s, x, own, pad = k.nc, k.s, k.ins["bertb_x"], k.t["own"], k.dram["xpad"]
src/bertb/load.py:27:    nc.sync.dma_start(out=own[0:64, 0, :], in_=x[bass.ds(pid * 64, 64), :]).then_inc(s.first["own"], 16)
src/bertb/load.py:29:        nc.sync.dma_start(out=own[WIN * g : WIN * g + WIN, 1, :], in_=x[bass.ds(pid * 32 + (SEG0 + 256 * g - 4), WIN), :]).then_inc(s.first["own"], 16)
src/bertb/load.py:31:    nc.sync.dma_start(out=own[2 * WIN : 3 * WIN, 1, :], in_=pad[bass.ds(pid * 32, WIN), :]).then_inc(s.first["own"], 16)
~~~

This look asks of check.log which tile pairs the other crashed workers name: is each error the hand_all write against the gm_bm read, or does a second pair appear?

~~~text
$ grep -rnE 'RaceCondition|without proper synchronization|PsumBank' check.log
31:bass_rust.RaceCondition: Multi-core race on timed_kernel/hand_all_160: prior op issued by core 6, current op issued by core 2 (detected on core 6)
93:bass_rust.RaceCondition: Multi-core race on timed_kernel/hand_all_160: prior op issued by core 2, current op issued by core 6 (detected on core 2)
155:bass_rust.RaceCondition: Multi-core race on timed_kernel/hand_all_160: prior op issued by core 0, current op issued by core 6 (detected on core 0)
217:bass_rust.RaceCondition: Multi-core race on timed_kernel/hand_all_160: prior op issued by core 4, current op issued by core 6 (detected on core 4)
279:bass_rust.RaceCondition: Multi-core race on timed_kernel/hand_all_160: prior op issued by core 3, current op issued by core 6 (detected on core 3)
341:bass_rust.RaceCondition: Multi-core race on timed_kernel/hand_all_160: prior op issued by core 7, current op issued by core 6 (detected on core 7)
403:bass_rust.RaceCondition: Multi-core race on timed_kernel/hand_all_160: prior op issued by core 5, current op issued by core 6 (detected on core 5)
463:E   concourse.bass_interp.WorkerRaceCondition: Worker process crashed during simulation: 1 (exit code 1), 3 (exit code 1), 4 (exit code 1), 5 (exit code 1), 6 (exit code 1), 7 (exit code 1), 8 (exit code 1)
464:E   Worker 1 raised bass_rust.RaceCondition: Multi-core race on timed_kernel/hand_all_160: prior op issued by core 0, current op issued by core 6 (detected on core 0)
465:E   WRITE(timed_kernel/hand_all_160) without proper synchronization with prior op READ(timed_kernel/gm_bm_116) which is core 0 DVE instruction #129, but this WRITE is only synchronized with core 0 DVE instructions through #125.
~~~

Each race error printed from check.log is on a hand_all write issued by core 6 or core 2; the other side, the gm_bm read by DVE instruction 129, is printed for core 0 alone, and no second pair was printed. src/cerebras/plan.py places its last offset at 60064, below these tiles. Does moving hand_all onto own's bytes, with gm_bm below it, leave a clean run?

The race detector names another core's write of hand_all (hand.py line 23) against the receiving core's DVE read of gm_bm (ffn.py line 108). hand_all spans 69248 to 69248+3072=72320 and gm_bm starts at 70208, so they share bytes. The change moved norm_m tile 0 behind ebf_project.send in schedule.py (line 78). The reading core's key and value sends carry its DVE clock through instruction 125, while the read is instruction 129, so the hand sender knows nothing of it. Swapping own and gm_bm in bertb/plan.py puts gm_bm at 67136 to 70208, and hand_all at 70208 then covers own, which ffn.project reads before the sends. ha_own moves from 66944 to 65792, because values writes it before gm_bm's last read.

~~~diff
--- a/src/bertb/plan.py
+++ b/src/bertb/plan.py
@@ -17,8 +17,8 @@
         ("vab", [128, 10, 2, 128], BF16, 54080),
         ("recv", [128, 8, LOC], BF16, 59200),
         ("rows0", [1, 2112], BF16, 62144),
-        ("own", [120, 2, D], BF16, 67136),
-        ("gm_bm", [120, 2, D], BF16, 70208),
+        ("gm_bm", [120, 2, D], BF16, 67136),
+        ("own", [120, 2, D], BF16, 70208),
         ("pm", [128, 8], F32, 73280),
         ("nm", [128, 16], BF16, 73312),
         ("y0", [120, 2, D], BF16, 73568),
--- a/src/ebf/plan.py
+++ b/src/ebf/plan.py
@@ -53,10 +53,10 @@
             ("h2T", [128, 6, OWN], BF16, 65792),
             ("hid1T", [128, 12, OWN], BF16, 66944),
             ("y1", [OWN, D], BF16, 61184),
-            ("hand_all", [128, 8, 6, 32], BF16, 69248),
+            ("hand_all", [128, 8, 6, 32], BF16, 70208),
             ("max_sum", [LOC, 24], F32, 27232),
             ("sel", [LOC, OWN], BF16, 27040),
-            ("ha_own", [128, 6, OWN], BF16, 66944),
+            ("ha_own", [128, 6, OWN], BF16, 65792),
             ("xhat3", [32, D], BF16, 54080),
             ("hand_own", [128, 6, 32], BF16, 58496),
         ],
~~~

The kernel likely passes: gm_bm and hand_all share no byte, the bytes under hand_all belonged to own, whose reads precede the key sends, and ha_own takes bytes that h2T receives only in the later MLP. The order of stages stays as the change set it.

~~~text
tile_stack_bertb_ebf_cerebras.py: 41 modules, 1874 lines
Relative error of output 0 in the simulator: 3.541e-03
Relative error of output 1 in the simulator: 5.658e-03
Relative error of output 2 in the simulator: 6.309e-03
1 passed
~~~

The fix was run again with one part left out at a time (lines of the changed kernel):
- src/bertb/plan.py:20: needed; without it: E   concourse.bass_interp.WorkerRaceCondition: Worker process crashed during simulation: 1 (exit code 1), 2 (exit code 1), 3 (exit code 1), 4 (exit code 1), 5 (exit code 1), 6 (exit code 1), 7 (exit c
- src/ebf/plan.py:56: needed; without it: E   concourse.bass_interp.WorkerRaceCondition: Worker process crashed during simulation: 3 (exit code 1), 4 (exit code 1), 5 (exit code 1), 6 (exit code 1), 7 (exit code 1), 8 (exit code 1)
- src/ebf/plan.py:59: needed; without it: E   concourse.bass_interp.WorkerFailure: Worker process crashed during simulation: 1 (exit code 1), 2 (exit code 1), 3 (exit code 1), 4 (exit code 1), 5 (exit code 1), 6 (exit code 1), 7 (exit code 1)

## Why

In the changed src/schedule.py, norm_m for tile 0 follows ebf_project.send, so DVE reads gm_bm (src/bertb/ffn.py line 108) after the DVE counts for which the key and value sends wait. hand_all, 69248 to 72320, overlapped gm_bm from 70208. The RaceCondition names core 6's write (src/ebf/hand.py line 23) against core 0's DVE instruction 129, synchronized only through 125. With gm_bm at 67136, own and hand_all at 70208 and ha_own at 65792, the run passed, stage order unchanged; with any one of the three tested lines left out, the check failed. The hand write raced in the change as first checked, where it covered a tile read after the key and value sends in program order, and held in the source before and the version that passed, where the bertb tiles under it were last read before those sends.

Read before the verdict: src/ebf/plan.py:1-80, src/bertb/plan.py:1-57, src/common/arena.py:1-33, src/ebf/project.py:1-70, src/ebf/attend.py:1-80, src/ebf/gate.py:1-66, src/bertb/ffn.py:75-114, src/ebf/taps.py:1-24, src/common/exchange.py:1-29, src/ebf/hand.py:1-24, src/common/vec.py:1-33.
